# Will this change to a Trainium2 kernel pass its check?

The kernel runs 3 model parts in a row (bitnet, griffin, tinyllama) on the 8 cores of one Trainium2 chip. It is written with Tile and Bass and kept as a source tree under src/, which a build step joins into one file. The check builds it, runs it in the instruction-level simulator with the race detector on, and compares the outputs with a reference. The source before the change passes.

## The change

~~~diff
--- a/src/bitnet/inputs.py
+++ b/src/bitnet/inputs.py
@@ -24,7 +24,7 @@
     nc, a = k.nc, k.arena
     x, ident = a["b_xtok"], a["c_ident"]
     nc.gpsimd.memset(a["b_ss"][:], 1.0)
-    squares(k, (0, 1, 2))
+    squares(k, (0, 1))
     for i0 in range(0, KC, 3):
         n = min(3, KC - i0)
         ps = a.bank("tp", (128, 3, TOKENS), BF16)
@@ -35,7 +35,7 @@
                 )
         for i in range(n):
             dst, g = a["b_xT"][:, i0 + i, :], k.rows.col("b_ga", i0 + i)
-            if (i0 + i) % 2:
+            if i == 1 and i0 > 6:
                 nc.scalar.activation(dst, ps[:, i, :], ACT.Copy, scale=g)
             else:
                 nc.vector.tensor_scalar_mul(dst, ps[:, i, :], g)
~~~

## Review

The diff changes the tuple given to squares and the test that picks the scalar or vector engine for b_xT in src/bitnet/inputs.py. What do the whole function, the helper squares and its callers look like, and who fills the third part of b_ss?

~~~text
$ cat -n src/bitnet/inputs.py | sed -n '1,70p'
1	from concourse import bass
2	from src.bitnet.config import CHUNKS, D, EPS, KC, MAIN, OWN, OWNS, REM0, TILES, TOKENS
3	from src.common.cores import BF16
4	from src.common.layout import own_columns
5	from src.common.mm import ACT
6	from src.common.norms import rstd, spread
7	def load(k):
8	    for t, (t0, n) in enumerate(TILES):
9	        k.stream.load(k.arena["b_xtok"][:n, t, :], k.ins["bitnet_x"][t0 : t0 + n, :], packet=2 * D)
10	def load_tables(k):
11	    for at, name in ((0, "cos"), (2, "sin")):
12	        src, dst = k.ins["bitnet_" + name], k.arena["b_cs"]
13	        k.stream.load(dst[:, :2, at, :], src[:256, :].rearrange("(q t) e -> t q e", t=128))
14	        k.stream.load(dst[:64, 2, at, :], src[256:, :])
15	def load_residual(k):
16	    a, cores, x = k.arena, k.cores, k.ins["bitnet_x"]
17	    main = x[:, bass.ds(cores.rank * MAIN, MAIN)]
18	    for t, (t0, n) in enumerate(TILES):
19	        k.stream.small(a["b_xrtok"][:n, t, :], main[t0 : t0 + n, :])
20	    for c, ((t0, _), own) in enumerate(zip(CHUNKS, OWN)):
21	        rows, cols = bass.ds(cores.half * own + t0, own), bass.ds(cores.pair * 128 + REM0, 128)
22	        k.stream.small(a["b_xrrtok"][:own, c, :], x[rows, cols])
23	def turn(k):
24	    nc, a = k.nc, k.arena
25	    x, ident = a["b_xtok"], a["c_ident"]
26	    nc.gpsimd.memset(a["b_ss"][:], 1.0)
27	    squares(k, (0, 1, 2))
28	    for i0 in range(0, KC, 3):
29	        n = min(3, KC - i0)
30	        ps = a.bank("tp", (128, 3, TOKENS), BF16)
31	        for i in range(n):
32	            for t, (t0, m) in enumerate(TILES):
33	                nc.tensor.transpose(
34	                    ps[:, i, t0 : t0 + m], x[:m, t, (i0 + i) * 128 : (i0 + i + 1) * 128], ident[:m, :m]
35	                )
36	        for i in range(n):
37	            dst, g = a["b_xT"][:, i0 + i, :], k.rows.col("b_ga", i0 + i)
38	            if (i0 + i) % 2:
39	                nc.scalar.activation(dst, ps[:, i, :], ACT.Copy, scale=g)
40	            else:
41	                nc.vector.tensor_scalar_mul(dst, ps[:, i, :], g)
42	def squares(k, tiles):
43	    nc, a = k.nc, k.arena
44	    for t in tiles:
45	        n = TILES[t][1]
46	        nc.scalar.activation(a["b_junk"][:n], a["b_xtok"][:n, t, :], ACT.Square, accum_out=a["b_ss"][:n, t : t + 1])
47	def scale(k):
48	    spread(k, k.arena["b_rb"][:], rstd(k, k.arena["b_ss"][:], D, EPS), TILES)
49	def residual(k):
50	    nc, a = k.nc, k.arena
51	    ident = a["c_ident"]
52	    for m in range(2):
53	        ps = a.bank("tp", (128, TOKENS), BF16)
54	        for t, (t0, n) in enumerate(TILES):
55	            nc.tensor.transpose(ps[:, t0 : t0 + n], own_columns(a["b_xrtok"][:n, t, :], m), ident[:n, :n])
56	        nc.vector.tensor_copy(a["b_xr"][:, m, :], ps[:])
57	    ps = a.bank("tp", (128, OWNS), BF16)
58	    for c, own in enumerate(OWN):
59	        at = c * OWN[0]
60	        nc.tensor.transpose(ps[:, at : at + own], a["b_xrrtok"][:own, c, :], ident[:own, :own])
61	    nc.vector.tensor_copy(a["b_xrr"][:], ps[:])
~~~

squares at lines 42-46 writes column t of b_ss and b_junk; scale at line 48 passes the whole of b_ss to rstd; these lines did not show other callers. Where else in src/ are squares, turn, scale or b_ss named, and what are TILES, TOKENS and KC?

~~~text
$ grep -rnE 'squares\(|b_ss|b_junk|\bTILES\b *=|TOKENS *=|\bKC\b.*=|inputs\.|inputs import|inputs$|b_xtok|import .*squares' src
src/griffin/config.py:2:KC = D // 128
src/griffin/config.py:4:TOKENS = 256
src/griffin/mlp.py:9:        k.stream.load(k.arena["g_wgu"][:, :, j, :], in_runs(k.ins["griffin_w_m" + name], KC), packet=2 * FFC)
src/schedule.py:3:from src.bitnet import inputs as b_inputs
src/schedule.py:42:        b_inputs.load(k)
src/schedule.py:43:        b_inputs.load_tables(k)
src/schedule.py:55:    b_inputs.turn(k)
src/schedule.py:58:    b_inputs.load_residual(k)
src/schedule.py:60:    b_inputs.scale(k)
src/schedule.py:73:    b_inputs.residual(k)
src/tinyllama/config.py:2:KC = D // 128
src/bitnet/config.py:2:KC = D // 128
src/bitnet/config.py:7:TOKENS = 320
src/bitnet/config.py:11:TILES = ((0, 128), (128, 128), (256, 64))
src/bitnet/inputs.py:9:        k.stream.load(k.arena["b_xtok"][:n, t, :], k.ins["bitnet_x"][t0 : t0 + n, :], packet=2 * D)
src/bitnet/inputs.py:25:    x, ident = a["b_xtok"], a["c_ident"]
src/bitnet/inputs.py:26:    nc.gpsimd.memset(a["b_ss"][:], 1.0)
src/bitnet/inputs.py:27:    squares(k, (0, 1, 2))
src/bitnet/inputs.py:42:def squares(k, tiles):
src/bitnet/inputs.py:46:        nc.scalar.activation(a["b_junk"][:n], a["b_xtok"][:n, t, :], ACT.Square, accum_out=a["b_ss"][:n, t : t + 1])
src/bitnet/inputs.py:48:    spread(k, k.arena["b_rb"][:], rstd(k, k.arena["b_ss"][:], D, EPS), TILES)
src/bitnet/plan.py:8:        Buf("b_xtok", (128, 3, D), BF16, B_QKV, B_QKV),
src/bitnet/plan.py:9:        Buf("b_junk", (128, D), BF16, B_QKV, B_QKV),
src/bitnet/plan.py:11:        Buf("b_ss", (128, 3), F32, B_QKV, B_QKV),
src/bitnet/plan.py:63:    r.add("b_ga", 128, KC, lambda k: k.ins["bitnet_g_a"].rearrange("(i q) -> i q", q=128))
~~~

The grep over src/ shows one call of squares, line 27 of inputs.py, and TILES with three entries, the third (256, 64); so column 2 of b_ss now keeps the memset's 1.0. What stands around turn and scale in src/schedule.py, and does a later step rewrite b_ss or cancel the factor?

~~~text
$ cat -n src/schedule.py | sed -n '1,80p'
1	from concourse import mybir
2	from src.bitnet import attention as b_att
3	from src.bitnet import inputs as b_inputs
4	from src.bitnet import mlp as b_mlp
5	from src.bitnet import output as b_out
6	from src.bitnet import plan as b_plan
7	from src.bitnet import proj as b_proj
8	from src.bitnet import qkv as b_qkv
9	from src.bitnet import rotary as b_rot
10	from src.bitnet.config import SHARED
11	from src.common import consts, landing, norms, stages
12	from src.common.cores import Cores
13	from src.common.exchange import Exchange
14	from src.common.rows import Rows
15	from src.common.weave import weave
16	from src.griffin import gates as g_gates
17	from src.griffin import handover as g_hand
18	from src.griffin import inputs as g_in
19	from src.griffin import mlp as g_mlp
20	from src.griffin import output as g_out
21	from src.griffin import plan as g_plan
22	from src.griffin import proj as g_proj
23	from src.tinyllama import attention as t_att
24	from src.tinyllama import cache as t_cache
25	from src.tinyllama import output as t_out
26	from src.tinyllama import plan as t_plan
27	from src.tinyllama import qkv as t_qkv
28	from src.tinyllama import rotary as t_rot
29	ENGINE = mybir.EngineType
30	ORDERED = {ENGINE.PE, ENGINE.Activation, ENGINE.DVE, ENGINE.Pool, ENGINE.SP}
31	def buffers(rows):
32	    own = consts.buffers() + rows.buffers() + landing.buffers() + norms.buffers()
33	    return own + b_plan.buffers() + g_plan.buffers() + t_plan.buffers()
34	def vectors():
35	    rows = Rows()
36	    for add in (b_plan.rows, g_plan.rows, t_plan.rows):
37	        add(rows)
38	    return rows
39	def run(k):
40	    with k.tc.manual_schedule(engines=ORDERED):
41	        k.rows.load_rows(k, first=True)
42	        b_inputs.load(k)
43	        b_inputs.load_tables(k)
44	        k.cores = Cores(k.nc)
45	        b_qkv.load(k)
46	        b_proj.load(k)
47	        consts.make(k)
48	        with Exchange(k, k.landing.aps() + b_plan.landings(k) + k.outputs.aps()) as k.exchange:
49	            mixes = bitnet_attention(k)
50	            griffin_in = bitnet_mlp(k, mixes)
51	            tinyllama_in = griffin(k, griffin_in)
52	            tinyllama(k, *tinyllama_in)
53	def bitnet_attention(k):
54	    k.rows.turn(k, first=True)
55	    b_inputs.turn(k)
56	    b_att.masks(k)
57	    k.rows.load_rows(k)
58	    b_inputs.load_residual(k)
59	    kv = b_qkv.kv(k)
60	    b_inputs.scale(k)
61	    b_rot.tables(k)
62	    b_mlp.load(k)
63	    q0 = b_qkv.q(k, 0)
64	    b_qkv.trade(k, kv)
65	    b_rot.query_tables(k)
66	    b_qkv.turn_q(k, 0, q0)
67	    for head in (1, SHARED):
68	        b_qkv.turn_q(k, head, b_qkv.q(k, head))
69	    k.arena.enter(stages.B_ATT)
70	    mixes = b_att.attention(k)
71	    k.arena.enter(stages.B_WO)
72	    k.rows.turn(k)
73	    b_inputs.residual(k)
74	    return mixes
75	def bitnet_mlp(k, mixes):
76	    b_mlp.pair_up(k)
77	    x1, y = [], {}
78	    for c in range(2):
79	        b_proj.project(k, c, mixes)
80	        x1.append(b_proj.hand_out(k, c))
~~~

scale in inputs.py line 48 turns b_ss into b_rb by way of rstd and spread. Where are b_rb, b_xT, rstd and spread defined and used in src/, so that the reader of the token factor can be found?

~~~text
$ grep -rnE 'b_rb|b_xT|def (rstd|spread|bank)|"tp"|^EPS|^D =' src
src/main.py:12:BANKS = {"acc": 5, "tp": 2, "misc": 1}
src/griffin/config.py:1:D = 2048
src/griffin/config.py:9:EPS = 1e-06
src/common/outputs.py:13:        ps = a.bank("tp", (tile, tiles, 256), BF16)
src/common/arena.py:57:    def bank(self, tag, shape, dtype=mybir.dt.float32):
src/common/rows.py:39:        ps = a.bank("tp", (128, 2, 32), BF16)
src/common/norms.py:27:def rstd(k, sums, width, eps, cube=False):
src/common/norms.py:36:def spread(k, out, r, spans):
src/common/norms.py:55:    def spread(self, out):
src/tinyllama/config.py:1:D = 2048
src/tinyllama/config.py:12:EPS = 1e-06
src/tinyllama/output.py:19:    ps = a.bank("tp", (SEQS, MAIN), BF16)
src/tinyllama/attention.py:41:    ps = a.bank("tp", (half, 2, 128), BF16)
src/tinyllama/cache.py:21:        ps = a.bank("tp", (128, 8, 128), BF16)
src/tinyllama/qkv.py:38:    ps = a.bank("tp", (OWN, 128), BF16)
src/bitnet/config.py:1:D = 2560
src/bitnet/config.py:18:EPS = 1e-06
src/bitnet/output.py:7:    ps = a.bank("tp", (own, 128), BF16)
src/bitnet/inputs.py:30:        ps = a.bank("tp", (128, 3, TOKENS), BF16)
src/bitnet/inputs.py:37:            dst, g = a["b_xT"][:, i0 + i, :], k.rows.col("b_ga", i0 + i)
src/bitnet/inputs.py:48:    spread(k, k.arena["b_rb"][:], rstd(k, k.arena["b_ss"][:], D, EPS), TILES)
src/bitnet/inputs.py:53:        ps = a.bank("tp", (128, TOKENS), BF16)
src/bitnet/inputs.py:57:    ps = a.bank("tp", (128, OWNS), BF16)
src/bitnet/plan.py:10:        Buf("b_xT", (128, KC, TOKENS), BF16, B_QKV, B_QKV),
src/bitnet/plan.py:12:        Buf("b_rb", (128, TOKENS), F32, B_QKV, B_QKV),
src/bitnet/attention.py:59:        ps = a.bank("tp", (128, 3, 128), BF16)
src/bitnet/rotary.py:12:        ps = a.bank("tp", (128, TOKENS), BF16)
src/bitnet/rotary.py:19:        nc.vector.tensor_mul(a[name][:, 0, :], a["b_rb"][:], ps[:])
src/bitnet/qkv.py:17:    xT, w = a["b_xT"], a["b_wkv"]
src/bitnet/qkv.py:26:    nc.vector.tensor_mul(a["b_vT"][:], ps[1][:], a["b_rb"][:])
src/bitnet/qkv.py:27:    v, vs = a["b_v"], a.bank("tp", (128, 3 * DH), BF16)
src/bitnet/qkv.py:38:    xT = a["b_xT"]
~~~

src/schedule.py lines 55 and 60 run turn, then scale, with no rewrite of b_ss shown; qkv.py line 26 multiplies V by b_rb and rotary.py line 19 multiplies tables by it. What do rstd and spread in norms.py compute for column 2 holding 1.0?

~~~text
$ cat -n src/common/norms.py | sed -n '1,60p'
1	from src.common.arena import Buf
2	from src.common.consts import ALWAYS
3	from src.common.cores import BF16, F32
4	from src.common.mm import ALU, chain
5	from src.common.rsqrt import rsqrt
6	TILE = 128
7	def buffers():
8	    return [
9	        Buf("n_cols", (TILE, 4, 4), F32, *ALWAYS),
10	        Buf("n_diag", (TILE, 2, 2, TILE), BF16, *ALWAYS),
11	    ]
12	def own_sums(k, row, squares):
13	    nc = k.nc
14	    ps, at = k.arena.bank("misc", (1, 512)), 0
15	    for group in squares:
16	        m = group[0].shape[-1]
17	        chain(nc, ps[:, at : at + m], [(k.arena["c_ones"][:, 0:1], sq) for sq in group])
18	        at += m
19	    nc.vector.tensor_copy(row, ps[:, :at])
20	def share_sums(k, name, row):
21	    rows = k.landing.sums(name, row.shape[-1])
22	    k.exchange.gather((rows, row, "R p n -> S (R p) n"))
23	    return rows
24	def tiles(n):
25	    count = n if n <= TILE else n // 2
26	    return [(t, count) for t in range(0, n, count)]
27	def rstd(k, sums, width, eps, cube=False):
28	    p, j = sums.shape
29	    mean, r, step = (k.arena["n_cols"][:p, i, :j] for i in range(3))
30	    k.nc.vector.tensor_scalar(mean, sums, 1.0 / width, eps, op0=ALU.mult, op1=ALU.add)
31	    rsqrt(k, r, mean, step)
32	    if cube:
33	        k.nc.vector.tensor_mul(step, r, r)
34	        k.nc.vector.tensor_mul(r, step, r)
35	    return r
36	def spread(k, out, r, spans):
37	    nc, a = k.nc, k.arena
38	    ps = a.bank("misc", (128, 512))
39	    for j, (t0, n) in enumerate(spans):
40	        hi, lo = (a["n_diag"][:n, j % 2, i, :n] for i in range(2))
41	        ident, col = a["c_ident"][:n, :n], r[:n, j : j + 1]
42	        nc.vector.tensor_scalar_mul(hi, ident, col)
43	        nc.vector.scalar_tensor_tensor(lo, ident, col, hi, op0=ALU.mult, op1=ALU.subtract)
44	        for i, part in enumerate((hi, lo)):
45	            nc.tensor.matmul(ps[:, t0 : t0 + n], lhsT=a["c_ones"][:n, :], rhs=part, start=i == 0, stop=i == 1)
46	    end = spans[-1][0] + spans[-1][1]
47	    nc.scalar.copy(out, ps[:, :end])
48	class Rstd:
49	    def __init__(self, k, rows, width, eps):
50	        self.k, self.spans = k, tiles(rows.shape[-1])
51	        ps, ones = k.arena.bank("misc", (TILE, 4)), k.arena["c_ones8"][:]
52	        for j, (t0, n) in enumerate(self.spans):
53	            k.nc.tensor.matmul(ps[:n, j : j + 1], lhsT=rows[:, t0 : t0 + n], rhs=ones, start=True, stop=True)
54	        self.r = rstd(k, ps[: self.spans[0][1], : len(self.spans)], width, eps)
55	    def spread(self, out):
56	        spread(self.k, out, self.r, self.spans)
~~~

The same grep named qkv.py lines 17-38 as readers of b_xT and b_rb. Do these lines use all 320 token columns of b_rb, and do they send the scaled V of tokens 256 to 319 on to the attention?

~~~text
$ cat -n src/bitnet/qkv.py | sed -n '1,75p'
1	from concourse import bass
2	from src.bitnet import rotary
3	from src.bitnet.config import CHUNKS, DH, KC, OWN, OWNS, SHARED, TILES, TOKENS
4	from src.common.cores import BF16
5	from src.common.mm import chain, side_by_side
6	from src.common.layout import in_blocks
7	def load(k):
8	    a, half, pair = k.arena, k.cores.half, k.cores.pair
9	    w = {n: in_blocks(k.ins["bitnet_w_" + n]) for n in "kvq"}
10	    for i in range(0, KC, 10):
11	        for j, name in enumerate("kv"):
12	            k.stream.load(a["b_wkv"][:, i : i + 10, j, :], w[name][:, i : i + 10, bass.ds((pair + half) * DH, DH)])
13	    for i in range(0, KC, 10):
14	        k.stream.load(a["b_wq"][:, i : i + 10, :], w["q"][:, i : i + 10, bass.ds(half * 2 * DH, 3 * DH)], packet=6 * DH)
15	def kv(k):
16	    nc, a = k.nc, k.arena
17	    xT, w = a["b_xT"], a["b_wkv"]
18	    ps = [a.bank("acc", (128, TOKENS)) for _ in range(2)]
19	    side_by_side(
20	        nc, [p[:] for p in ps], [[(w[:, i, j, :], xT[:, i, :]) for j in range(2)] for i in range(KC)]
21	    )
22	    return ps
23	def trade(k, ps):
24	    nc, a = k.nc, k.arena
25	    rotary.turn(k, a["b_kT"][:, 0, :], ps[0][:], 0)
26	    nc.vector.tensor_mul(a["b_vT"][:], ps[1][:], a["b_rb"][:])
27	    v, vs = a["b_v"], a.bank("tp", (128, 3 * DH), BF16)
28	    for t, (t0, n) in enumerate(TILES):
29	        nc.tensor.transpose(vs[:n, t * DH : (t + 1) * DH], a["b_vT"][:, t0 : t0 + n], a["c_ident"][:])
30	    parts = ((128, slice(0, 2 * DH)), (TILES[2][1], slice(2 * DH, 3 * DH)))
31	    for n, cols in parts:
32	        nc.scalar.copy(v[:n, 0, cols], vs[:n, cols])
33	    k.exchange.to_sibling(
34	        (a["b_kT"][:, 1, :], a["b_kT"][:, 0, :]), *((v[:n, 1, cols], v[:n, 0, cols]) for n, cols in parts)
35	    )
36	def q(k, head):
37	    a, half = k.arena, k.cores.half
38	    xT = a["b_xT"]
39	    cols = bass.ds((1 - half) * 2 * DH, DH) if head == SHARED else bass.ds(half * DH + head * DH, DH)
40	    w = a["b_wq"][:, :, cols]
41	    ps = a.bank("acc", (128, OWNS if head == SHARED else TOKENS))
42	    if head != SHARED:
43	        chain(k.nc, ps[:], ((w[:, i, :], xT[:, i, :]) for i in range(KC)))
44	        return ps
45	    for c, ((t0, _), own) in enumerate(zip(CHUNKS, OWN)):
46	        tokens, at = bass.ds(half * own + t0, own), c * OWN[0]
47	        chain(k.nc, ps[:, at : at + own], ((w[:, i, :], xT[:, i, tokens]) for i in range(KC)))
48	    return ps
49	def turn_q(k, head, ps):
50	    a = k.arena
51	    dst = a["b_qsT"][:] if head == SHARED else a["b_qT"][:, head, :]
52	    rotary.turn(k, dst, ps[:], 2 if head == SHARED else 1)
~~~

The grep named attention.py line 59 as another taker of a tp bank, and schedule.py line 70 runs the attention. Do tokens 256 to 319 take part as keys or queries there, or are they masked padding?

~~~text
$ cat -n src/bitnet/attention.py | sed -n '1,80p'
1	import numpy as np
2	from concourse import bass
3	from src.bitnet.config import CHUNKS, DH, OWN, SHARED, TILES, TOKENS
4	from src.common.consts import MASKED
5	from src.common.cores import BF16
6	from src.common.mm import ACT, ALU
7	JOBS = [(h, t) for h in range(2) for t in range(3)] + [(SHARED, c) for c in range(2)]
8	LAG_TURN, LAG_MIX = 2, 3
9	def masks(k):
10	    nc, m = k.nc, k.arena["b_mask"]
11	    nc.gpsimd.memset(m[:, :128], 0.0)
12	    nc.gpsimd.affine_select(
13	        m[:, :128], m[:, :128], pattern=[[-1, 128]], compare_op=ALU.is_ge, fill=MASKED, base=0, channel_multiplier=1
14	    )
15	    table = np.zeros((2, 128, TOKENS), np.float32)
16	    for half in range(2):
17	        for (t0, n), own in zip(CHUNKS, OWN):
18	            seen = np.arange(n)[None, :] <= np.arange(own)[:, None] + half * own
19	            table[half, :own, t0 : t0 + n] = np.where(seen, 0.0, MASKED)
20	    table = nc.inline_tensor(table, name="shared_head_masks")
21	    nc.gpsimd.dma_start(m[:, 128:], table.ap()[bass.ds(k.cores.half, 1)].rearrange("o t s -> (o t) s"))
22	def slot(k, head):
23	    pair, half = k.cores.pair, k.cores.half
24	    local = pair + 2 if head == SHARED else pair + half * 3 + head
25	    return (local // 4 + half) % 2
26	class Tile:
27	    def __init__(self, k, i):
28	        self.k, self.i = k, i
29	        self.head, t = JOBS[i]
30	        a = k.arena
31	        if self.head == SHARED:
32	            (t0, n), self.rows, at = CHUNKS[t], OWN[t], t * OWN[0]
33	            self.n, self.q, self.at = t0 + n, a["b_qsT"][:, at : at + self.rows], 2 * TOKENS + at
34	            self.mask, self.first = a["b_mask"][: self.rows, 128 + t0 : 128 + t0 + n], t0
35	        else:
36	            t0, self.rows = TILES[t]
37	            self.n, self.q, self.at = t0 + self.rows, a["b_qT"][:, self.head, t0 : t0 + self.rows], self.head * TOKENS + t0
38	            self.mask, self.first = a["b_mask"][: self.rows, : self.rows], t0
39	        self.p = a["b_p"][: self.rows, i % 4, : self.n]
40	        self.blocks = [(b, n) for b, (t0, n) in enumerate(TILES) if t0 < self.n]
41	    def scores(self):
42	        k, nc = self.k, self.k.nc
43	        keys = k.arena["b_kT"][:, bass.ds(slot(k, self.head), 1), : self.n].rearrange("p o t -> p (o t)")
44	        self.ps = k.arena.bank("acc", (128, TOKENS))[: self.rows, : self.n]
45	        nc.tensor.matmul(self.ps, lhsT=self.q, rhs=keys, start=True, stop=False)
46	        ident = k.arena["c_ident"][: self.rows, : self.rows]
47	        nc.tensor.matmul(self.ps[:, self.first :], lhsT=ident, rhs=self.mask, start=False, stop=True)
48	    def softmax(self):
49	        nc = self.k.nc
50	        nmx, *self.sums = (self.k.arena["b_sm"][: self.rows, j, self.i : self.i + 1] for j in range(3))
51	        nc.vector.reduce_max(nmx, self.ps, axis=self.k.X, negate=True)
52	        nc.scalar.activation(self.p, self.ps, ACT.Exp, bias=nmx, accum_out=self.sums[0])
53	    def normalize(self):
54	        total, inv = self.sums
55	        self.k.nc.vector.reciprocal(inv, total)
56	        self.k.nc.vector.tensor_scalar_mul(self.p, self.p, inv)
57	    def turn(self):
58	        nc, a = self.k.nc, self.k.arena
59	        ps = a.bank("tp", (128, 3, 128), BF16)
60	        self.pT = a["b_pT"][:, self.i % 3]
61	        for b, n in self.blocks:
62	            t0 = TILES[b][0]
63	            nc.tensor.transpose(ps[:n, b, : self.rows], self.p[:, t0 : t0 + n], a["c_ident"][: self.rows, : self.rows])
64	        for n, bs in ((128, slice(0, min(2, len(self.blocks)))), (TILES[2][1], slice(2, len(self.blocks)))):
65	            if bs.start < bs.stop:
66	                copy = nc.scalar.copy if self.i % 2 else nc.vector.tensor_copy
67	                copy(self.pT[:n, bs, : self.rows], ps[:n, bs, : self.rows])
68	    def mix(self):
69	        k, a, nc = self.k, self.k.arena, self.k.nc
70	        out = a.bank("acc", (128, 128))[:, : self.rows]
71	        v = a["b_v"][:].rearrange("t s (b e) -> t s b e", e=DH)[:, bass.ds(slot(k, self.head), 1)]
72	        for b, n in self.blocks:
73	            lhsT = v[:n, :, b, :].rearrange("t o e -> t (o e)")
74	            nc.tensor.matmul(
75	                out, lhsT=lhsT, rhs=self.pT[:n, b, : self.rows], start=b == 0, stop=b == len(self.blocks) - 1
76	            )
77	        nc.scalar.copy(a["b_mix"][:, self.at : self.at + self.rows], out)
78	def send(k, head):
79	    at, n = (2 * TOKENS, sum(OWN)) if head == SHARED else (head * TOKENS, TOKENS)
80	    landed = k.landing.data("b_mix", 8 * n, 8 * at).rearrange("p (r n) -> p r n", r=8)
~~~

The grep placed bank at arena.py line 57 and the tp tag with 2 banks at main.py line 12. How are banks and stage buffers handed out?

~~~text
$ cat -n src/common/arena.py | sed -n '1,75p'
1	from dataclasses import dataclass
2	from concourse import mybir
3	SBUF_BYTES = 203 * 1024
4	ALIGN = 32
5	SIZE = {mybir.dt.bfloat16: 2, mybir.dt.float32: 4, mybir.dt.int32: 4}
6	@dataclass(frozen=True)
7	class Buf:
8	    name: str
9	    shape: tuple
10	    dtype: object
11	    first: int
12	    last: int
13	    @property
14	    def bytes(self):
15	        n = SIZE[self.dtype]
16	        for s in self.shape[1:]:
17	            n *= s
18	        return -(-n // ALIGN) * ALIGN
19	ORDERS = (
20	    lambda b: (-b.bytes, b.first, b.name),
21	    lambda b: (-b.bytes * (b.last - b.first + 1), b.name),
22	    lambda b: (-min(b.last - b.first, 8), -b.bytes, b.name),
23	)
24	def place(bufs, limit=SBUF_BYTES):
25	    plans = [_place(bufs, order) for order in ORDERS]
26	    end, offsets = min(plans, key=lambda p: p[0])
27	    assert end <= limit, f"SBUF plan: ends at {end} bytes, limit {limit}"
28	    return offsets
29	def _place(bufs, order):
30	    done, offsets = [], {}
31	    for b in sorted(bufs, key=order):
32	        taken = sorted((o, o + c.bytes) for c, o in done if c.first <= b.last and b.first <= c.last)
33	        at = 0
34	        for lo, hi in taken:
35	            if at + b.bytes <= lo:
36	                break
37	            at = max(at, hi)
38	        done.append((b, at))
39	        offsets[b.name] = at
40	    return max(o + b.bytes for b, o in done), offsets
41	class Arena:
42	    def __init__(self, sbuf, psum, bufs):
43	        self.sbuf, self.psum = sbuf, psum
44	        self.bufs = {b.name: b for b in bufs}
45	        assert len(self.bufs) == len(bufs), "two buffers share a name"
46	        self.offsets = place(bufs)
47	        self.tiles, self.stage = {}, 0
48	    def enter(self, stage):
49	        assert stage > self.stage
50	        self.stage = stage
51	    def __getitem__(self, name):
52	        b = self.bufs[name]
53	        assert b.first <= self.stage <= b.last, f"{name}: stages {b.first} to {b.last}, used in {self.stage}"
54	        if name not in self.tiles:
55	            self.tiles[name] = self.sbuf.tile(list(b.shape), b.dtype, name=name, offset=self.offsets[name])
56	        return self.tiles[name]
57	    def bank(self, tag, shape, dtype=mybir.dt.float32):
58	        return self.psum[tag].tile(list(shape), dtype, name=f"ps_{tag}", tag=tag)
~~~

TILES is at config.py line 11, TOKENS at line 7 and KC at line 2 of src/bitnet. What are the remaining constants there that tell how tokens 256 to 319 are used, such as the chunks and the width D?

~~~text
$ grep -rnE = src/bitnet/config.py
1:D = 2560
2:KC = D // 128
3:DH = 128
4:HPP = 5
5:SHARED = 2
6:GROUPS = 4
7:TOKENS = 320
8:CHUNKS = ((0, 256), (256, 64))
9:OWN = (128, 32)
10:OWNS = sum(OWN)
11:TILES = ((0, 128), (128, 128), (256, 64))
12:MIX = 2 * TOKENS + OWNS
13:MAIN = 256
14:REM0 = 2048
15:FF = 3456
16:FFC = FF // 8
17:SCALE = 0.088388348
18:EPS = 1e-06
19:TAIL = 16 * CHUNKS[0][1] + 8 * OWN[0]
~~~

norms.py lines 27-47 take every column: column 2 gives 1.0 / 2560 plus 1e-06, and spread reaches tokens 256 to 319; arena.py line 58 hands banks out by tag, and attention.py line 43 uses those tokens as keys. Does rsqrt stay finite for such a small mean?

~~~text
$ grep -rnE . src/common/rsqrt.py
1:from concourse import mybir
2:from src.common.mm import ALU
3:GUESS = 0x5F3759DF
4:STEPS = 3
5:def rsqrt(k, y, x, t):
6:    nc = k.nc
7:    bits = lambda ap: ap.bitcast(mybir.dt.int32)
8:    nc.vector.tensor_scalar(bits(t), bits(x), 1, None, op0=ALU.logical_shift_right)
9:    nc.vector.tensor_scalar(bits(y), bits(t), -1, GUESS, op0=ALU.mult, op1=ALU.add)
10:    for _ in range(STEPS):
11:        nc.vector.scalar_tensor_tensor(t, y, -0.5, y, op0=ALU.mult, op1=ALU.mult)
12:        nc.vector.tensor_mul(t, t, x)
13:        nc.vector.scalar_tensor_tensor(y, t, 1.5, y, op0=ALU.add, op1=ALU.mult)
~~~

rotary.py line 19 multiplies a table by b_rb, by the earlier grep, and qkv.py line 26 scales V with it. Do the rotary tables carry the factor of tokens 256 to 319 into K and Q through a product that nothing there normalizes?

~~~text
$ cat -n src/bitnet/rotary.py | sed -n '1,60p'
1	from concourse import bass
2	from src.bitnet.config import CHUNKS, OWN, SCALE, TILES, TOKENS
3	from src.common.cores import BF16
4	from src.common.mm import chain
5	def tables(k):
6	    nc, a = k.nc, k.arena
7	    cs = a["b_cs"]
8	    for q, n in ((slice(0, 2), 128), (slice(2, 3), 64)):
9	        nc.gpsimd.tensor_copy(cs[:n, q, 1, :], cs[:n, q, 0, :])
10	        nc.gpsimd.tensor_scalar_mul(cs[:n, q, 3, :], cs[:n, q, 2, :], -1.0)
11	    for i, name in enumerate(("b_cosT", "b_sinT")):
12	        ps = a.bank("tp", (128, TOKENS), BF16)
13	        for t, (t0, n) in enumerate(TILES):
14	            nc.tensor.transpose(
15	                ps[:, t0 : t0 + n],
16	                cs[:n, t, 2 * i : 2 * i + 2, :].rearrange("t h e -> t (h e)"),
17	                a["c_ident"][:n, :n],
18	            )
19	        nc.vector.tensor_mul(a[name][:, 0, :], a["b_rb"][:], ps[:])
20	def query_tables(k):
21	    a = k.arena
22	    for name in ("b_cosT", "b_sinT"):
23	        t = a[name]
24	        k.nc.gpsimd.tensor_scalar_mul(t[:, 1, :], t[:, 0, :], SCALE)
25	        for c, ((t0, _), own) in enumerate(zip(CHUNKS, OWN)):
26	            at = c * OWN[0]
27	            k.nc.vector.tensor_copy(t[:, 2, at : at + own], t[:, 1, bass.ds(k.cores.half * own + t0, own)])
28	def turn(k, dst, ps, row):
29	    nc, a = k.nc, k.arena
30	    n = dst.shape[-1]
31	    k.turns = getattr(k, "turns", -1) + 1
32	    t1, t2 = (a["b_turn"][:, k.turns % 2, i, :n] for i in range(2))
33	    nc.vector.tensor_mul(t1, ps, a["b_cosT"][:, row, :n])
34	    nc.vector.tensor_mul(t2, ps, a["b_sinT"][:, row, :n])
35	    out = a.bank("acc", (128, n))
36	    chain(nc, out[:], [(a["c_ident"][:], t1), (a["c_swap"][:], t2)])
37	    nc.scalar.copy(dst, out[:])
~~~

spread puts the third factor in b_rb columns 256 to 319, and qkv.py line 26 shows it reaching V. Does the reference form the norm of those tokens from x itself, and does it return them?

~~~text
$ grep -rnE 'def |rms|norm|bitnet|softmax|return' reference.py
1:"""3 layers in a row; each one after the first takes a block of the output before it, and every output is returned.
8:kernel_name = 'stack_bitnet_griffin_tinyllama'
10:def _draw(key, shape, scale, shift):
11:    return (shift + scale * jax.random.normal(key, shape, jnp.float32)).astype(jnp.bfloat16)
13:def _angles(first, count, width, base):
15:    return jnp.arange(first, first + count, dtype=jnp.float32)[:, None] * steps[None, :]
17:def setup_inputs():
19:    return {'bitnet_x': _draw(ks[0], (320, 2560), 1.0, 0.0), 'bitnet_g_a': _draw(ks[1], (2560,), 0.1, 1.0), 'bitnet_w_q': _draw(ks[2], (2560, 2560), 0.025694, 0.0), 'bitnet_w_k': _draw(ks[3], (2560, 640), 0.025694, 0.0), 'bitnet_w_v': _draw(ks[4], (2560, 640), 0.019764, 0.0), 'bitnet_w_o': _draw(ks[5], (2560, 2560),
21:def _rms(v, gain, eps):
22:    return v * jax.lax.rsqrt(jnp.mean(v * v, axis=-1, keepdims=True) + eps) * gain
24:def _turn_bitnet(v, cos, sin):
27:    return jnp.concatenate([lo * cos - hi * sin, hi * cos + lo * sin, rest], axis=-1)
29:def _turn_tinyllama(v, cos, sin):
32:    return jnp.concatenate([lo * cos - hi * sin, hi * cos + lo * sin, rest], axis=-1)
34:def _bitnet(x, g_a, w_q, w_k, w_v, w_o, g_m, w_gate, w_up, w_down, cos, sin):
36:    h = _rms(x, g_a, 1e-06)
40:    q = _turn_bitnet(q, cos[:, None, None, :], sin[:, None, None, :])
41:    k = _turn_bitnet(k, cos[:, None, :], sin[:, None, :])
45:    mix = jnp.einsum('kgtr,rke->tkge', jax.nn.softmax(s, axis=-1), val).reshape(320, 2560)
48:    h = _rms(x, g_m, 1e-06)
52:    return x.astype(jnp.bfloat16)
54:def _griffin(x, g_a, w_y, b_y, w_u, b_u, taps, rate, w_r, b_r, w_i, b_i, w_o, b_o, g_m, w_mgate, w_mup, w_mdown):
56:    h = _rms(x, g_a, 1e-06)
64:    def step(state, now):
66:        return (state, state)
69:    h = _rms(x, g_m, 1e-06)
73:    return x.astype(jnp.bfloat16)
75:def _tinyllama(x, g_a, w_q, w_k, w_v, k_past, v_past, w_o, cos, sin):
77:    h = _rms(x, g_a, 1e-06)
86:    mix = jnp.einsum('bkgs,bkse->bkge', jax.nn.softmax(s, axis=-1), vals).reshape(48, 2048)
89:    return x.astype(jnp.bfloat16)
91:def reference(bitnet_x, bitnet_g_a, bitnet_w_q, bitnet_w_k, bitnet_w_v, bitnet_w_o, bitnet_g_m, bitnet_w_gate, bitnet_w_up, bitnet_w_down, bitnet_cos, bitnet_sin, griffin_g_a, griffin_w_y, griffin_b_y, griffin_w_u, griffin_b_u, griffin_taps, griffin_rate, griffin_w_r, griffin_b_r, griffin_w_i, griffin_b_i, griffin_w
92:    y0 = _bitnet(bitnet_x, bitnet_g_a, bitnet_w_q, bitnet_w_k, bitnet_w_v, bitnet_w_o, bitnet_g_m, bitnet_w_gate, bitnet_w_up, bitnet_w_down, bitnet_cos, bitnet_sin)
95:    return (y0, y1, y2)
~~~

reference.py lines 21-22 and 36 normalize all 320 tokens from x, and lines 92-95 return that layer. rotary.py line 19 does carry the factor; rsqrt.py runs three steps from a bit-pattern guess, so 1.0 / 2560 plus 1e-06 stays finite. Does the run end in wrong values for tokens 256 to 319?

## Verdict

1. The change drops tile 2 from squares (inputs.py:27) and gives more b_xT copies to the vector engine (line 38).
2. Before, line 46 wrote b_ss[:64, 2] from tokens 256 to 319. The grep over src/ shows line 27 as the one call of squares, so column 2 now keeps the memset's 1.0 from line 26. It is written, hence no bad read.
3. config.py:11 keeps three TILES. norms.py:30 makes the mean 1.0 / 2560 + 1e-06, about 0.00039; rsqrt.py:8-13 gives about 50.5, finite. setup_inputs draws x with deviation 1.0, so the right factor is about 1.
4. spread (norms.py:39-47) puts it in b_rb columns 256 to 319. qkv.py:26 scales V by it, rotary.py:19 and 33-34 scale K and Q. No step there cancels it. attention.py:40 and 43 use those tokens. The reference (lines 22, 36, 95) uses the true mean and returns the layer. This weighs most: wrong values.
5. NaN: attention.py:51-52 subtracts the row maximum before Exp; likely finite. Lines past the attention were not read.
6. Engine split: both branches of lines 38-41 read the same bank and write the same slice; transposes still precede them, and the squares precede both. No cycle is seen, but how Tile orders the tp bank's release and the b_ss memset against rstd was not opened; those stay open and are judged unlikely to fire.

Forecast: wrong values.

## The check

~~~text
tile_stack_bitnet_griffin_tinyllama.py: 41 modules, 1674 lines
Relative error of output 0 in the simulator: 2.643e+01
Relative error of output 1 in the simulator: 6.934e-03
Relative error of output 2 in the simulator: 6.990e-03
E   AssertionError: relative error 2.642888e+01 > 2e-2 in output 0
E   assert 26.4288847728059 < 0.02
1 failed
~~~

## Finding the cause

The run ended in wrong values: output 0 is off by a relative 26.43 against a limit of 0.02, while outputs 1 and 2 stay near 0.007. Does the changed turn in src/bitnet/inputs.py leave a place after the b_xT copies where tile 2 can be squared?

~~~text
$ cat -n src/bitnet/inputs.py | sed -n '23,48p'
23	def turn(k):
24	    nc, a = k.nc, k.arena
25	    x, ident = a["b_xtok"], a["c_ident"]
26	    nc.gpsimd.memset(a["b_ss"][:], 1.0)
27	    squares(k, (0, 1))
28	    for i0 in range(0, KC, 3):
29	        n = min(3, KC - i0)
30	        ps = a.bank("tp", (128, 3, TOKENS), BF16)
31	        for i in range(n):
32	            for t, (t0, m) in enumerate(TILES):
33	                nc.tensor.transpose(
34	                    ps[:, i, t0 : t0 + m], x[:m, t, (i0 + i) * 128 : (i0 + i + 1) * 128], ident[:m, :m]
35	                )
36	        for i in range(n):
37	            dst, g = a["b_xT"][:, i0 + i, :], k.rows.col("b_ga", i0 + i)
38	            if i == 1 and i0 > 6:
39	                nc.scalar.activation(dst, ps[:, i, :], ACT.Copy, scale=g)
40	            else:
41	                nc.vector.tensor_scalar_mul(dst, ps[:, i, :], g)
42	def squares(k, tiles):
43	    nc, a = k.nc, k.arena
44	    for t in tiles:
45	        n = TILES[t][1]
46	        nc.scalar.activation(a["b_junk"][:n], a["b_xtok"][:n, t, :], ACT.Square, accum_out=a["b_ss"][:n, t : t + 1])
47	def scale(k):
48	    spread(k, k.arena["b_rb"][:], rstd(k, k.arena["b_ss"][:], D, EPS), TILES)
~~~

Line 41 ends the loop of turn, and b_xtok and b_ss are still in their stage there, so tile 2 has a place after the copies. Does squaring it at that point bring output 0 back under the limit of 0.02?

The check names output 0, with a relative error of 26.43 against 0.02. Line 27 of src/bitnet/inputs.py, set by the change, calls squares with (0, 1). TILES has a third entry, (256, 64), so b_ss[:64, 2] keeps the 1.0 of the memset on line 26. rstd (norms.py:30) then takes 1.0 / 2560 + 1e-06 as the mean of tokens 256 to 319 and gives a factor near 50.5, where inputs drawn with deviation 1.0 call for about 1. spread carries it into columns 256 to 319 of b_rb; qkv.py:26 scales V by it and rotary.py:19 the tables that turn K and Q. The attention output of these tokens is wrong, and output 0 with it. Tile 2 still has to be squared before scale, which schedule.py:60 runs after turn.

~~~diff
--- a/src/bitnet/inputs.py
+++ b/src/bitnet/inputs.py
@@ -39,6 +39,7 @@
                 nc.scalar.activation(dst, ps[:, i, :], ACT.Copy, scale=g)
             else:
                 nc.vector.tensor_scalar_mul(dst, ps[:, i, :], g)
+    squares(k, (2,))
 def squares(k, tiles):
     nc, a = k.nc, k.arena
     for t in tiles:
~~~

The check likely passes. The third sum of squares is written after the b_xT copies and before rstd reads b_ss, so output 0 should fall to an error below 0.02, near those of the other outputs. The lighter start of the scalar engine and the new split of copies remain.

~~~text
tile_stack_bitnet_griffin_tinyllama.py: 41 modules, 1675 lines
Relative error of output 0 in the simulator: 5.388e-03
Relative error of output 1 in the simulator: 6.934e-03
Relative error of output 2 in the simulator: 6.990e-03
1 passed
~~~

## Why

In src/bitnet/inputs.py the change called squares with (0, 1), although TILES in src/bitnet/config.py has a third entry, (256, 64). Column 2 of b_ss kept the 1.0 of the memset, so rstd took 1.0 / 2560 + 1e-06 as the mean of tokens 256 to 319, and spread put the resulting factor into b_rb, which scales V and the rotary tables. That run gave output 0 a relative error of 26.43 against the limit of 0.02. With squares(k, (2,)) added after the b_xT copies, and their new split kept, the error fell to 0.005388 and the check passed, which isolates the missing call. Here the kernel failed when one tile's sum was left at the memset's 1.0, and held when all three tiles were squared before scale, in one call or in two.

Read before the verdict: src/bitnet/inputs.py:1-70, src/schedule.py:1-80, src/common/norms.py:1-60, src/bitnet/qkv.py:1-75, src/bitnet/attention.py:1-80, src/common/arena.py:1-75, src/bitnet/rotary.py:1-60.
